# Will this change to a Trainium2 kernel pass its check?

The kernel runs 3 model parts in a row (ast, owsm, falcon3) on the 8 cores of one Trainium2 chip. It is written with Tile and Bass and kept as a source tree under src/, which a build step joins into one file. The check builds it, runs it in the instruction-level simulator with the race detector on, and compares the outputs with a reference. The source before the change passes.

## The change

~~~diff
--- a/src/ast/attend.py
+++ b/src/ast/attend.py
@@ -13,7 +13,7 @@
     for h in range(3):
         b, off, v0 = (0, Q * h, 0) if h < 2 else (1, 0, 64)
         for lo, n in Q_TILES:
-            tiles.append(Tile(a["qt"][:, b, off + lo:off + lo + n], a["kt"][:, b, :], lambda j, v0=v0: a["v"][:, j, v0:v0 + 128], n, h, lo))
+            tiles.append(Tile(a["qt"][:, b, off + lo:off + lo + n], a["kt"][:, b, :], lambda j, v0=v0: a["v"][:, j, v0:v0 + 128], n, h, lo, ready[b]))
     s.free.take(s.dve, of=["send"])
     done = []
     def finish(h, mixed, mark):
@@ -22,7 +22,6 @@
         out = sent(a)[rows, :, h // 2, :]
         done.append(s.dve.step(nc.vector.tensor_scalar(out, mixed[rows, 0:Q].rearrange("p (c t) -> p c t", c=8), project.bias(s, project.VA + h // 2, rows), None, ALU.add)))
         return done[-1]
-    s.pe.wait(*ready)
     Pipeline(s, tiles, finish).run({1: lambda: s.pe.wait(*project.values(s, relayed))})
     arrived, free = s.exchange.scatter(f"scatter_a{l}", got(a), sent(a), "R p s b t -> s p b (R t)", [done[-1]])
     s.free.give("send", free)
--- a/src/ast/config.py
+++ b/src/ast/config.py
@@ -4,5 +4,5 @@
 EXCHANGES = ["gather_a0", "scatter_a0", "gather_a1", "scatter_a1", "y0"]
 TURN_BANKS, OUT_BANKS, UP_BANKS, BIAS_BANK, WARM_BANK = (4, 5), (0, 1), (2, 3, 6, 7), 7, 6
 WARM_NORM, WARM_GATHER, WARM_SCATTER, WARM_FEED = 14, 20, 12, 8
-HOLDS = ["a0up5", "a1up5"]
+HOLDS = [("load", "a0oA"), ("load", "a0down1"), ("used", "a0up5"), ("used", "a1up5")]
 
--- a/src/ast/feed.py
+++ b/src/ast/feed.py
@@ -5,12 +5,13 @@
 from src.common.arena import T
 ACT = mybir.ActivationFunctionType
 TILES = 6
-def run(s, l, after):
+def run(s, l, after, meanwhile):
     nc, a = s.nc, s.a
     for i, b in enumerate(UP_BANKS):
         hidden.open_bank(s, b, f"a{l}b_up", 128 * TILES * i, TILES, s.rows.pick(f"a{l}b_up", T))
     warm.keep(s, TURN_BANKS[0], WARM_FEED)
     ready = norm.feed_forward(s, l, [after])
+    meanwhile()
     rhs, gelu = [a["hmine"][:, k, :] for k in range(KT)], []
     s.free.take(s.act, of=["hidt"])
     for i, b in enumerate(UP_BANKS):
--- a/src/ast/layer.py
+++ b/src/ast/layer.py
@@ -1,11 +1,15 @@
 from src.ast import attend, feed, norm, output, project
-def run(s, l, x, after, meanwhile):
+def run(s, l, x, after, others):
     got = norm.attention(s, l, x, after)
+    s.sp.wait(got)
+    others[0]()
     s.stream.release(got)
-    meanwhile()
     folded, biases = project.prepare(s, l)
     ready = project.keys_and_queries(s, l, got, folded, biases)
     arrived = attend.run(s, l, ready, project.relay(s, got))
+    if l == 0:
+        s.stream.release(arrived)
+    others[1]()
     out = output.run(s, l, arrived)
-    return feed.run(s, l, out)
+    return feed.run(s, l, out, others[2])
 
--- a/src/ast/project.py
+++ b/src/ast/project.py
@@ -8,7 +8,7 @@
 COLUMNS = {QA: ("q", 0), QB: ("q", 128), KA: ("k", 0), KB: ("k", 128), VA: ("v", 0), VB: ("v", 64)}
 PART = {"q": 0, "k": 192, "v": 384}
 def prepare(s, l):
-    w = s.stream.get(f"a{l}qkv", s.pe, s.pool)
+    w = s.stream.get(f"a{l}qkv", s.pe, s.dve)
     norm_bias = [s.cols[0].col16(f"a{l}b_a", k) for k in range(KT)]
     columns = [(f"a{l}b_{n}", lo, [w[:, k, PART[n] + lo:PART[n] + lo + 128] for k in range(KT)], norm_bias) for n, lo in COLUMNS.values()]
     _, biases = fold.bias_columns(s, BIAS_BANK, 0, columns, [s.rows.ready(), s.cols[0].ready])
@@ -20,7 +20,7 @@
     hall = a["hall"][:, :, 0:KT * T].rearrange("p c (k t) -> p c k t", k=KT)
     warm.keep(s, WARM_BANK, WARM_GATHER)
     pe.wait(folded, got)
-    half = bass.ds((s.pid % 2) * HALF, HALF)
+    half = bass.ds((s.core(pe) % 2) * HALF, HALF)
     def chain(bank, lo, rhs):
         s.free.take(pe, of=[bank])
         for k in range(KT):
@@ -35,15 +35,15 @@
         n = (128, 64)[block]
         s.act.wait(keys(kb, lo), biases)
         out = a["kt"][0:n, block, :].rearrange("p (i c) -> p i c", i=2)
-        marks.append(s.act.step(nc.scalar.activation(out, a.bank(kb[0], Q, 2)[0:n], ACT.Identity, bias=bias(s, c, slice(0, n)))))
+        copied = s.act.step(nc.scalar.activation(out, a.bank(kb[0], Q, 2)[0:n], ACT.Identity, bias=bias(s, c, slice(0, n))))
         for b in kb:
-            s.free.give(b, marks[-1])
+            s.free.give(b, copied)
         s.dve.wait(queries(qb, 128 * block), biases)
         for h in range(2 - block):
             rows = slice(64 * h, 64 * h + 64)
             out = a["qt"][rows, block, Q * h:Q * h + Q]
             done = s.dve.step(nc.vector.tensor_scalar(out, a.bank(qb, Q)[rows], bias(s, (QA, QB)[block], rows), 0.125, ALU.add, ALU.mult))
-        marks.append(done)
+        marks.append((copied, done))
         s.free.give(qb, done)
     s.stream.done(f"a{l}qkv", pe.last())
     return marks
--- a/src/common/attention.py
+++ b/src/common/attention.py
@@ -2,8 +2,8 @@
 ALU, ACT, AX = mybir.AluOpType, mybir.ActivationFunctionType, mybir.AxisListType
 SCORES, TURN, MIX = ((0, 1), (2, 3)), (4, 5), (6, 7)
 class Tile:
-    def __init__(self, q, k, v, nq, group, at, bias=None):
-        self.q, self.k, self.v, self.nq, self.group, self.at, self.bias = q, k, v, nq, group, at, bias
+    def __init__(self, q, k, v, nq, group, at, ready, bias=None):
+        self.q, self.k, self.v, self.nq, self.group, self.at, self.ready, self.bias = q, k, v, nq, group, at, ready, bias
 class Pipeline:
     def __init__(self, s, tiles, finish):
         self.s, self.nc, self.tiles, self.finish = s, s.nc, tiles, finish
@@ -16,6 +16,7 @@
         return self.s.a["prob"][0:self.tiles[t].nq, t % 3]
     def scores(self, t):
         s, nc, x = self.s, self.nc, self.tiles[t]
+        s.pe.wait(*x.ready)
         s.free.take(s.pe, of=SCORES[t % 2])
         out = s.a.bank(SCORES[t % 2][0], 320, 2)[0:x.nq]
         for i in range(2):
--- a/src/common/fold.py
+++ b/src/common/fold.py
@@ -15,9 +15,9 @@
     s.free.give(bank, done)
     return used, done
 def gains(s, out, w, columns, after):
-    g = s.pool
-    g.wait(*after)
+    v = s.dve
+    v.wait(*after)
     for k, c in enumerate(columns):
-        mark = g.step(s.nc.gpsimd.tensor_scalar(out[:, k], w[:, k], c, None, ALU.mult))
+        mark = v.step(s.nc.vector.tensor_scalar(out[:, k], w[:, k], c, None, ALU.mult))
     return mark
 
--- a/src/common/setup.py
+++ b/src/common/setup.py
@@ -15,16 +15,16 @@
         s.act.wait(s.dve.step(nc.vector.memset(a["stats"][:, c:c + 1], eps)))
     s.ident = consts.identity(s)
     s.pe.wait(consts.fill(s, s.dve, "zeros"), s.ident)
-    s.cols = [Columns(s, 0, ast_plan.columns(ins))]
-    s.rows = Rows(s, ast_plan.rows(ins, 0) + owsm_plan.rows(ins, 4), consts.fill(s, s.dve, "rows"))
+    s.cols = [Columns(s, s.act, 0, ast_plan.columns(ins))]
+    s.rows = Rows(s, ast_plan.rows(ins, 0) + owsm_plan.rows(ins, 4), consts.fill(s, s.pool, "rows"))
     return x.all()
 def rest(s):
     nc, a, ins = s.nc, s.a, s.ins
     s.act.step(nc.scalar.copy(a["x"][0:T, 0:768], a["y_bf"][0:T, 0:768]))
-    s.cols[0].turn(s.ident)
+    s.cols[0].turn(s.ident, 0)
     s.dve.wait(*[consts.fill(s, s.pool, n) for n in ("qt", "kt", "send")][-1:])
     s.act.wait(s.pool.last())
     s.flip = consts.flip(s)
-    s.cols += [Columns(s, 1, owsm_plan.columns(ins) + owsm_plan.taps(ins)), Columns(s, 2, owsm_plan.merge_taps(ins) + falcon_plan.columns(ins))]
+    s.cols += [Columns(s, s.sp, 1, owsm_plan.columns(ins) + owsm_plan.taps(ins)), Columns(s, s.sp, 2, owsm_plan.merge_taps(ins) + falcon_plan.columns(ins))]
     s.positions = owsm_plan.positions(s)
 
--- a/src/common/state.py
+++ b/src/common/state.py
@@ -7,8 +7,12 @@
         nc = tc.nc
         engines = {"pe": nc.tensor, "act": nc.scalar, "dve": nc.vector, "pool": nc.gpsimd, "sp": nc.sync}
         self.pe, self.act, self.dve, self.pool, self.sp = (Line(tc, e, n) for n, e in engines.items())
-        self.pid = nc.partition_id()
+        self.pid = {}
         self.rows = self.cols = self.stream = self.exchange = None
+    def core(self, line):
+        if line not in self.pid:
+            self.pid[line] = line.eng.partition_id()
+        return self.pid[line]
     def table(self, name):
         self.nc.scalar.preload_act_table_set(name + "_and_others")
 
--- a/src/common/stream.py
+++ b/src/common/stream.py
@@ -6,7 +6,7 @@
         self.name, self.shape, self.parts = name, shape, parts
         self.bytes = arena.size(shape, arena.BF)
 class Stream:
-    def __init__(self, tc, sp, pe, touch, pieces, first, holds):
+    def __init__(self, tc, sp, pe, touch, pieces, holds):
         self.nc, self.sp, self.pe, self.touch, self.pieces = tc.nc, sp, pe, touch, pieces
         self.lanes = [Loads(tc, f"lane{i}") for i in range(LANES)]
         self.index = {p.name: i for i, p in enumerate(pieces)}
@@ -18,10 +18,9 @@
             p.at, at = at, at + p.bytes
             p.need = max((j + 1 for j, q in live if q.at < p.at + p.bytes and p.at < q.at + q.bytes), default=0)
             live = [(j, q) for j, q in live if j >= p.need] + [(i, p)]
-        self.holds = [self.index[first]]
-        for name in holds:
-            used = self.index[name] + 1
-            self.holds.append(next(i for i, p in enumerate(pieces) if p.need > used))
+        for kind, name in holds:
+            i = self.index[name]
+            self.holds.append(i if kind == "load" else next(j for j, p in enumerate(pieces) if p.need > i + 1))
     def run(self):
         while self.next < len(self.pieces) and self.pieces[self.next].need <= len(self.used) and self.next not in self.holds[:1]:
             p, lane = self.pieces[self.next], self.lanes[self.next % LANES]
--- a/src/common/vectors.py
+++ b/src/common/vectors.py
@@ -21,26 +21,26 @@
         one = self.s.a["ident"][:, r:r + 1]
         return one if n == 1 else one.broadcast_to([P, n])
 class Columns:
-    def __init__(self, s, block, table):
+    def __init__(self, s, line, block, table):
         self.s, self.where, self.block, self.loads = s, {}, block, Loads(s.tc, f"cols{block}")
         self.rows = 0
         for names, src in table:
             k = src.shape[0]
             for i, name in enumerate(names):
                 self.where[name] = 128 * block + self.rows + i * (k // len(names))
-            self.loads.start(s.nc.scalar.dma_start(out=s.a["stage"][self.rows:self.rows + k, block, :], in_=src))
+            self.loads.start(line.eng.dma_start(out=s.a["stage"][self.rows:self.rows + k, block, :], in_=src))
             self.rows += k
         assert self.rows <= P
-    def turn(self, ident):
+    def turn(self, ident, bank):
         s, n = self.s, self.rows
-        out = s.a.bank_bf(self.block, P)[:, 0:n]
+        out = s.a.bank_bf(bank, P)[:, 0:n]
         s.pe.wait(ident, self.loads.all())
-        s.free.take(s.pe, of=[self.block])
+        s.free.take(s.pe, of=[bank])
         s.dve.wait(s.pe.step(s.nc.tensor.transpose(out, s.a["stage"][0:n, self.block, :], s.a["ident"][0:n, 0:n])))
         at = slice(128 * self.block, 128 * self.block + n)
         s.dve.step(s.nc.vector.tensor_copy(s.a["cols"][:, at], out))
         self.ready = s.dve.step(s.nc.vector.tensor_copy(s.a["cols16"][:, at], out))
-        s.free.give(self.block, self.ready)
+        s.free.give(bank, self.ready)
     def col(self, name, k):
         at = self.where[name] + k
         return self.s.a["cols"][:, at:at + 1]
--- a/src/falcon3/down.py
+++ b/src/falcon3/down.py
@@ -25,7 +25,7 @@
 def residual(s, y1, got):
     loads = Loads(s.tc, "fres")
     s.sp.wait(got)
-    loads.start(s.nc.sync.dma_start(out=s.a["fres"][0:N], in_=y1[FIRST:FIRST + N, bass.ds((s.pid % 4) * 256, 256)]))
+    loads.start(s.nc.sync.dma_start(out=s.a["fres"][0:N], in_=y1[FIRST:FIRST + N, bass.ds((s.core(s.sp) % 4) * 256, 256)]))
     return loads.all()
 def finish(s, got, res):
     nc, a, ps = s.nc, s.a, s.a.bank(SUM_BANK, 256)[0:N]
--- a/src/owsm/attend.py
+++ b/src/owsm/attend.py
@@ -11,12 +11,11 @@
     for h in range(2):
         for i in range(5):
             window = a["hankel"][:, h, 512 - 128 * i:1152 - 128 * i]
-            tiles.append(Tile(a["qt"][:, h, 128 * i:128 * i + 128], a["kt"][:, 0, :], lambda j: a["v"][:, j, 0:128], 128, 5 * h + i, 0, (a["flip"][:], window)))
+            tiles.append(Tile(a["qt"][:, h, 128 * i:128 * i + 128], a["kt"][:, 0, :], lambda j: a["v"][:, j, 0:128], 128, 5 * h + i, 0, ready, (a["flip"][:], window)))
     def finish(g, mixed, mark):
         rows, t = slice(64 * (g // 5), 64 * (g // 5) + 64), 1 + 128 * (g % 5)
         s.dve.wait(mark)
         return s.dve.step(nc.vector.tensor_scalar(a["mixn"][rows, t:t + 128], mixed[rows, 0:128], a["biases"][rows, project.V:project.V + 1], None, ALU.add))
-    s.pe.wait(*ready)
     Pipeline(s, tiles, finish).run({1: lambda: s.pe.wait(*project.values(s, relayed))} | hooks)
     m = a["mixn"][:]
     windows = bass.AP(tensor=m.tensor, offset=m.offset, ap=[list(m.ap[0]), [T, 8], [1, WIN]])
--- a/src/owsm/config.py
+++ b/src/owsm/config.py
@@ -6,5 +6,5 @@
 CONV_BANKS, LOC_BANKS, ATT_BANKS, MERGE_BANKS = (0, 1), (2, 3), (4, 5), ((6, 7), (0, 1))
 SUM_BANKS, UP_BANKS, WARM_BANK = (2, 3), (0, 1, 6, 7), 4
 WARM_NORM, WARM_MLP = 14, 8
-HOLDS = ["mup3"]
+HOLDS = [("used", "in3"), ("used", "mup3")]
 
--- a/src/owsm/edges.py
+++ b/src/owsm/edges.py
@@ -22,7 +22,7 @@
     nc, a, g = s.nc, s.a, s.pool
     g.wait(got)
     for near, side, u, t in ((0, 1, 0, 0), (2, 0, EDGE + T, WIN - 1)):
-        slot = a["edges"][:, bass.ds(s.pid + near, 1), side, :]
+        slot = a["edges"][:, bass.ds(s.core(g) + near, 1), side, :]
         e = slot[:, 0, 0:FLAG].rearrange("p (k e) -> p k e", k=8)
         g.step(nc.gpsimd.tensor_copy(a["uext"][:, :, u:u + EDGE], e[:, :, 0:EDGE]))
         g.step(nc.gpsimd.tensor_copy(a["aext"][:, :, t:t + 1], e[:, :, EDGE:EDGE + 1]))
--- a/src/owsm/layer.py
+++ b/src/owsm/layer.py
@@ -15,6 +15,7 @@
     s.dve.wait(clean)
     extended = []
     arrived = attend.run(s, [*ready, positions.all()], relayed, {6: lambda: extended.append(edges.extend(s, edges_got))})
+    s.stream.release(arrived)
     y0_home()
     loc = local.run(s, extended[0], taps)
     att = output.run(s, arrived)
--- a/src/owsm/plan.py
+++ b/src/owsm/plan.py
@@ -28,6 +28,6 @@
     loads = Loads(s.tc, "positions")
     for h in range(2):
         src = s.ins["owsm_pos_bias"][h:h + 1, :]
-        loads.start(s.nc.scalar.dma_start(out=s.a["hankel"][:, h, :], in_=bass.AP(tensor=src.tensor, offset=src.offset, ap=[[1, P], [1, 1152]])))
+        loads.start(s.nc.sync.dma_start(out=s.a["hankel"][:, h, :], in_=bass.AP(tensor=src.tensor, offset=src.offset, ap=[[1, P], [1, 1152]])))
     return loads
 
--- a/src/owsm/project.py
+++ b/src/owsm/project.py
@@ -5,15 +5,16 @@
 ALU, ACT = mybir.AluOpType, mybir.ActivationFunctionType
 Q, K, V = range(3)
 def prepare(s):
-    nc, g, w, out = s.nc, s.pool, s.stream.get("oqkv", s.pe, s.pool), s.a["wfold"]
+    nc, v, w, out = s.nc, s.dve, s.stream.get("oqkv", s.pe, s.dve), s.a["wfold"]
     norm_bias = [s.cols[1].col16("b_a", k) for k in range(KT)]
     _, biases = fold.bias_columns(s, BIAS_BANK, 0, [(f"b_{n}", 0, [w[:, i, k, :] for k in range(KT)], norm_bias) for i, n in enumerate("qkv")], [])
     by_tile = w[:].rearrange("p n k f -> p k n f")
     into = out[:, :, 0:384].rearrange("p k (n f) -> p k n f", n=3)
     mark = fold.gains(s, into, by_tile, [s.cols[1].col("g_a", k) for k in range(XT)], [])
     twins = s.a["hallk"][:, 0:KT - XT, 0:384].rearrange("p k (n f) -> p k n f", n=3)
-    g.wait(fold.gains(s, twins, by_tile[:, XT:KT], [s.cols[1].col("g_a", k) for k in range(XT, KT)], []))
-    mark = g.step(nc.gpsimd.tensor_tensor(into[:, 0:KT - XT], into[:, 0:KT - XT], twins, ALU.add))
+    v.wait(fold.gains(s, twins, by_tile[:, XT:KT], [s.cols[1].col("g_a", k) for k in range(XT, KT)], []))
+    mark = v.step(nc.vector.tensor_tensor(into[:, 0:KT - XT], into[:, 0:KT - XT], twins, ALU.add))
+    s.free.give("hallk", mark)
     return mark, biases
 def clear(s):
     g = s.pool
@@ -48,6 +49,7 @@
 def relay(s, got):
     nc, a = s.nc, s.a
     s.pool.wait(got)
+    s.free.take(s.pool, of=["hallk"])
     for i in range(2):
         src = a["hall"][:, 4 * i:4 * i + 4, 0:XT * T].rearrange("p c (k t) -> p k c t", k=XT)
         mark = s.pool.step(nc.gpsimd.tensor_copy(a["hallk"][:].rearrange("p k (c t) -> p k c t", c=C)[:, :, 4 * i:4 * i + 4], src))
--- a/src/owsm/taps.py
+++ b/src/owsm/taps.py
@@ -4,8 +4,8 @@
 PLACES = [("taps", "tap", TAPS, k, j) for k in range(8) for j in range(TAPS)] + [("mtaps", "mtap", MERGE_TAPS, k, j) for k in range(16) for j in range(MERGE_TAPS)]
 def build(s, part, parts):
     n = len(PLACES)
-    s.pool.wait(s.cols[1].ready, s.cols[2].ready)
+    s.dve.wait(s.cols[1].ready, s.cols[2].ready)
     for tile, name, m, k, j in PLACES[n * part // parts:n * (part + 1) // parts]:
-        mark = s.pool.step(s.nc.gpsimd.tensor_scalar(s.a[tile][:, m * k + j, :], s.a["ident"][:], s.cols[1 if name == "tap" else 2].col(f"{name}{j}", k), None, ALU.mult))
+        mark = s.dve.step(s.nc.vector.tensor_scalar(s.a[tile][:, m * k + j, :], s.a["ident"][:], s.cols[1 if name == "tap" else 2].col(f"{name}{j}", k), None, ALU.mult))
     return mark
 
--- a/src/schedule.py
+++ b/src/schedule.py
@@ -29,16 +29,22 @@
     def done(self):
         return self.home, 1, [self.rows[:, :]]
 def layers(s, y0):
-    mark, x, clean = setup.begin(s), s.a["y_bf"][0:T, 0:768], None
+    mark, x = setup.begin(s), s.a["y_bf"][0:T, 0:768]
+    clean, made = [], []
+    def columns():
+        for i, c in enumerate(s.cols[1:]):
+            c.turn(s.ident, ast_config.TURN_BANKS[i])
+        clean.append(edges.clear(s))
+    def diagonals(l):
+        made.append(taps.build(s, l, ast_config.LAYERS))
+    def nothing():
+        pass
     for l in range(ast_config.LAYERS):
-        mark = ast_layer.run(s, l, x, [mark], (lambda: None) if l else (lambda: setup.rest(s)))
-        if l == 0:
-            for c in s.cols[1:]:
-                c.turn(s.ident)
-            clean = edges.clear(s)
-        made, x = taps.build(s, l, 2), s.a["x"][0:T, 0:768]
+        others = [nothing if l else lambda: setup.rest(s), nothing if l else columns, lambda: diagonals(l)]
+        mark = ast_layer.run(s, l, x, [mark], others)
+        x = s.a["x"][0:T, 0:768]
     last = mark
-    return owsm_layer.run(s, mark, made, clean, s.positions, lambda: y0.send(last), y0.arrive)
+    return owsm_layer.run(s, mark, made[-1], clean[0], s.positions, lambda: y0.send(last), y0.arrive)
 def run(tc, ins, outs):
     s = State(tc, ins, outs)
     nc, a = s.nc, s.a
@@ -48,14 +54,14 @@
     with nc.allow_low_precision("bf16 matmul operands"), tc.collective(replica_groups=CORES, shared_outs=shared, sems=2 * len(names)) as handle:
         s.exchange = Exchange(s, handle, names)
         pieces = ast_plan.pieces(ins) + owsm_plan.pieces(ins) + falcon_plan.pieces(ins)
-        s.stream = Stream(tc, s.sp, s.pe, a.touch, pieces, "a0up0", ast_config.HOLDS + owsm_config.HOLDS)
+        s.stream = Stream(tc, s.sp, s.pe, a.touch, pieces, ast_config.HOLDS + owsm_config.HOLDS)
         with section(s, "layers", [y0.done()]):
             mark = layers(s, y0)
         nc.sync.dma_start(out=outs[0][:, :], in_=y0.rows[:, :])
         with section(s, "falcon", [y1.done()]):
             got = falcon_norm.send(s, mark)
             s.stream.release(got)
-            y1.send(mark)
+            y1.send(got)
             res = down.residual(s, y1.rows, y1.got)
             hid = hidden.run(s, falcon_norm.gain(s, got))
             y1.arrive()
~~~

## Review

The diff moves folds to the vector engine, splits the waits before attention, and changes the holds of the weight stream. In what order does the stream load its pieces, what do need, holds and release do, and what does get wait for?

~~~text
$ cat -n src/common/stream.py | sed -n '1,44p'
1	from src.common import arena
2	from src.common.order import Loads
3	LANES = 4
4	class Piece:
5	    def __init__(self, name, shape, parts):
6	        self.name, self.shape, self.parts = name, shape, parts
7	        self.bytes = arena.size(shape, arena.BF)
8	class Stream:
9	    def __init__(self, tc, sp, pe, touch, pieces, first, holds):
10	        self.nc, self.sp, self.pe, self.touch, self.pieces = tc.nc, sp, pe, touch, pieces
11	        self.lanes = [Loads(tc, f"lane{i}") for i in range(LANES)]
12	        self.index = {p.name: i for i, p in enumerate(pieces)}
13	        self.next, self.used, self.tile, self.landed, self.holds = 0, [], {}, {}, []
14	        at, live = arena.RING, []
15	        for i, p in enumerate(pieces):
16	            if at + p.bytes > arena.END:
17	                at = arena.RING
18	            p.at, at = at, at + p.bytes
19	            p.need = max((j + 1 for j, q in live if q.at < p.at + p.bytes and p.at < q.at + q.bytes), default=0)
20	            live = [(j, q) for j, q in live if j >= p.need] + [(i, p)]
21	        self.holds = [self.index[first]]
22	        for name in holds:
23	            used = self.index[name] + 1
24	            self.holds.append(next(i for i, p in enumerate(pieces) if p.need > used))
25	    def run(self):
26	        while self.next < len(self.pieces) and self.pieces[self.next].need <= len(self.used) and self.next not in self.holds[:1]:
27	            p, lane = self.pieces[self.next], self.lanes[self.next % LANES]
28	            self.sp.wait(lane.all(), *self.used[p.need - 1:p.need] if p.need else ())
29	            t = self.tile[p.name] = self.touch(self.nc.alloc_sbuf_tensor_at("w_" + p.name, p.shape, arena.BF, offset=p.at))
30	            for where, src in p.parts:
31	                lane.start(self.nc.sync.dma_start(out=t[where], in_=src))
32	            self.landed[p.name] = lane.all()
33	            self.next += 1
34	    def release(self, mark):
35	        self.holds.pop(0)
36	        self.sp.wait(mark)
37	        self.run()
38	    def get(self, name, *lines):
39	        for line in lines or (self.pe,):
40	            line.wait(self.landed[name])
41	        return self.touch(self.tile[name])
42	    def done(self, name, mark):
43	        self.used += [mark] * (self.index[name] + 1 - len(self.used))
44	        self.run()
~~~

The stream waits on sync for the lane and for the mark of the piece whose bytes it reuses, and it takes its ring from src/common/arena.py. Where does the arena place each tile, which tiles share bytes, and what does touch do?

~~~text
$ cat -n src/common/arena.py | sed -n '1,54p'
1	from concourse import mybir
2	BF, F32 = mybir.dt.bfloat16, mybir.dt.float32
3	BASE, END = 16512, 229344
4	P, T, C = 128, 80, 8
5	def size(shape, dtype):
6	    n = 1
7	    for d in shape[1:]:
8	        n *= d
9	    return -(-n * (2 if dtype == BF else 4) // 32) * 32
10	def plan(entries, at):
11	    out = {}
12	    for name, shape, dtype in entries:
13	        out[name] = (at, shape, dtype)
14	        at += size(shape, dtype)
15	    return out, at
16	FIXED, AT = plan([
17	    ("ident", [P, P], BF), ("flip", [P, P], BF), ("cols", [P, 384], F32), ("cols16", [P, 384], BF), ("stage", [P, 3, P], BF), ("zeros", [P, 512], BF), ("rows", [P, 3072], BF), ("stats", [P, 64], F32),
18	    ("small", [P, 64], F32), ("biases", [P, 16], F32), ("x", [P, 1024], F32), ("y_bf", [P, 1024], BF), ("xhat", [P, 1024], BF),
19	    ("xmine", [P, 8 * T], BF), ("hmine", [P, 8, T], BF), ("hall", [P, C, 8 * T], BF), ("send", [P, C, 84], BF), ("recv", [P, C * 84], BF),
20	    ("hidt", [P, 24, T], BF),
21	], BASE)
22	ATTEND, ATTEND_END = plan([
23	    ("hallk", [P, 6, C * T], BF), ("wfold", [P, 6, 576], BF), ("qt", [P, 2, 640], BF), ("kt", [P, 2, 640], BF),
24	    ("v", [P, 5, 192], BF), ("prob", [P, 3, 640], BF), ("probt", [P, 3, 5, P], BF),
25	], AT)
26	OWSM, OWSM_END = plan([
27	    ("hloc", [P, 8, T], BF), ("aext", [P, 8, 82], BF), ("u32", [P, 1024], F32), ("uext", [P, 8, 86], BF),
28	    ("edge", [P, 2, 40], BF), ("edges", [P, 10, 2, 40], BF), ("gated", [P, 8, 82], BF), ("pair", [P, 16, 82], BF),
29	    ("merged", [P, 16, T], BF), ("hankel", [P, 2, 1152], BF), ("taps", [P, 40, P], BF), ("mtaps", [P, 48, P], BF),
30	    ("valid", [P, 96], BF), ("pick", [P, 2, 96], BF), ("mixn", [P, 672], BF),
31	], ATTEND_END)
32	SETUP, _ = plan([("raw", [P, 2, P], F32)], FIXED["hidt"][0])
33	FALCON, FALCON_END = plan([
34	    ("fh", [P, 16, 96], BF), ("fsilu", [P, 2, 384], F32), ("fhid", [P, 8, 96], BF), ("fpart", [P, 2048], BF),
35	    ("fgot", [P, C, 256], BF), ("fres", [P, 256], BF), ("ffin", [P, 256], BF), ("fout", [P, C, 256], BF),
36	], ATTEND["hallk"][0])
37	assert FALCON_END <= ATTEND_END
38	RING = OWSM_END
39	PLAN = FIXED | ATTEND | OWSM | SETUP | FALCON
40	class Arena:
41	    def __init__(self, tc):
42	        self.nc = tc.nc
43	        self.slab = self.nc.alloc_sbuf_tensor("arena", [P, (END - self.nc.sbuf_base) // 2 - 64], BF)
44	        self.psum = self.nc.alloc_psum_tensor("banks", [P, 8, 512], F32)
45	        self.t = {name: self.nc.alloc_sbuf_tensor_at(name, shape, dtype, offset=at) for name, (at, shape, dtype) in PLAN.items()}
46	        self.touched = {}
47	    def __getitem__(self, name):
48	        return self.touch(self.t[name])
49	    def touch(self, tensor):
50	        return self.touched.setdefault(tensor.name, tensor)
51	    def bank(self, b, width, n=1):
52	        return self.psum[:, b:b + n, 0:width] if n > 1 else self.psum[:, b, 0:width]
53	    def bank_bf(self, b, width):
54	        return self.psum[:, b, 0:width // 2].bitcast(BF)
~~~

The stream lines import Loads from src/common/order.py. What do step, wait, last, take and give do, and can take miss a give that comes later in program order?

~~~text
$ cat -n src/common/order.py | sed -n '1,38p'
1	class Line:
2	    def __init__(self, tc, eng, name):
3	        self.eng, self.sem, self.n, self.seen = eng, tc.alloc_semaphore(name), 0, {}
4	    def step(self, inst):
5	        inst.then_inc(self.sem, 1)
6	        self.n += 1
7	        return self, self.n
8	    def last(self):
9	        return self, self.n
10	    def wait(self, *marks):
11	        for by, n in marks:
12	            if n > self.seen.get(by, 0):
13	                self.eng.wait_ge(by.sem, n)
14	                self.seen[by] = n
15	class Loads:
16	    def __init__(self, tc, name):
17	        self.sem, self.n = tc.alloc_semaphore(name), 0
18	    def start(self, dma):
19	        dma.then_inc(self.sem, 16)
20	        self.n += 16
21	    def all(self):
22	        return self, self.n
23	class Arrival:
24	    def __init__(self, handle):
25	        self.handle, self.sem, self.n = handle, handle.sem, 0
26	    def add(self, n):
27	        self.n += n
28	        return self, self.n
29	class Credits:
30	    def __init__(self):
31	        self.users = {}
32	    def take(self, *lines, of):
33	        for name in of:
34	            marks = self.users.pop(name, ())
35	            for line in lines:
36	                line.wait(*marks)
37	    def give(self, name, *marks):
38	        self.users[name] = [*self.users.get(name, ()), *marks]
~~~

Credits hold only the gives that stand earlier in emission order. Which waits do the projections of the ast layers hold, and which engine fills kt, qt and v?

~~~text
$ cat -n src/ast/project.py | sed -n '1,71p'
1	import concourse.bass as bass
2	from concourse import mybir
3	from src.ast.config import BIAS_BANK, HALF, KT, Q, WARM_BANK, WARM_GATHER
4	from src.common import fold, warm
5	from src.common.arena import C, T
6	ALU, ACT = mybir.AluOpType, mybir.ActivationFunctionType
7	QA, QB, KA, KB, VA, VB = range(6)
8	COLUMNS = {QA: ("q", 0), QB: ("q", 128), KA: ("k", 0), KB: ("k", 128), VA: ("v", 0), VB: ("v", 64)}
9	PART = {"q": 0, "k": 192, "v": 384}
10	def prepare(s, l):
11	    w = s.stream.get(f"a{l}qkv", s.pe, s.pool)
12	    norm_bias = [s.cols[0].col16(f"a{l}b_a", k) for k in range(KT)]
13	    columns = [(f"a{l}b_{n}", lo, [w[:, k, PART[n] + lo:PART[n] + lo + 128] for k in range(KT)], norm_bias) for n, lo in COLUMNS.values()]
14	    _, biases = fold.bias_columns(s, BIAS_BANK, 0, columns, [s.rows.ready(), s.cols[0].ready])
15	    return fold.gains(s, s.a["wfold"], w, [s.cols[0].col(f"a{l}g_a", k) for k in range(KT)], [s.cols[0].ready]), biases
16	def bias(s, c, rows=slice(0, 128)):
17	    return s.a["biases"][rows, c:c + 1]
18	def keys_and_queries(s, l, got, folded, biases):
19	    nc, a, pe, w = s.nc, s.a, s.pe, s.a["wfold"]
20	    hall = a["hall"][:, :, 0:KT * T].rearrange("p c (k t) -> p c k t", k=KT)
21	    warm.keep(s, WARM_BANK, WARM_GATHER)
22	    pe.wait(folded, got)
23	    half = bass.ds((s.pid % 2) * HALF, HALF)
24	    def chain(bank, lo, rhs):
25	        s.free.take(pe, of=[bank])
26	        for k in range(KT):
27	            mm = nc.tensor.matmul(a.bank(bank, Q), w[:, k, lo:lo + 128], rhs(k), start=k == 0, stop=k == KT - 1)
28	        return pe.step(mm)
29	    def keys(banks, lo):
30	        return [chain(b, lo, lambda k: hall[:, 4 * i:4 * i + 4, k, :]) for i, b in enumerate(banks)][-1]
31	    def queries(bank, lo):
32	        return chain(bank, lo, lambda k: hall[:, :, k, half])
33	    marks = []
34	    for block, c, lo, kb, qb in ((0, KA, 192, (0, 1), 2), (1, KB, 320, (4, 5), 3)):
35	        n = (128, 64)[block]
36	        s.act.wait(keys(kb, lo), biases)
37	        out = a["kt"][0:n, block, :].rearrange("p (i c) -> p i c", i=2)
38	        marks.append(s.act.step(nc.scalar.activation(out, a.bank(kb[0], Q, 2)[0:n], ACT.Identity, bias=bias(s, c, slice(0, n)))))
39	        for b in kb:
40	            s.free.give(b, marks[-1])
41	        s.dve.wait(queries(qb, 128 * block), biases)
42	        for h in range(2 - block):
43	            rows = slice(64 * h, 64 * h + 64)
44	            out = a["qt"][rows, block, Q * h:Q * h + Q]
45	            done = s.dve.step(nc.vector.tensor_scalar(out, a.bank(qb, Q)[rows], bias(s, (QA, QB)[block], rows), 0.125, ALU.add, ALU.mult))
46	        marks.append(done)
47	        s.free.give(qb, done)
48	    s.stream.done(f"a{l}qkv", pe.last())
49	    return marks
50	def relay(s, got):
51	    nc, a = s.nc, s.a
52	    s.pool.wait(got)
53	    for i in range(2):
54	        src = a["hall"][:, 4 * i:4 * i + 4, 0:KT * T].rearrange("p c (k t) -> p k c t", k=KT)
55	        mark = s.pool.step(nc.gpsimd.tensor_copy(a["hallk"][:].rearrange("p k (c t) -> p k c t", c=C)[:, :, 4 * i:4 * i + 4], src))
56	    return mark
57	def values(s, relayed):
58	    nc, a, pe, w = s.nc, s.a, s.pe, s.a["wfold"]
59	    pe.wait(relayed)
60	    marks = []
61	    for i, (b, n) in enumerate(((6, 2), (7, 2), (6, 1))):
62	        s.free.take(pe, of=[b])
63	        for j in range(n):
64	            t = 128 * (2 * i + j)
65	            for k in range(KT):
66	                mm = nc.tensor.matmul(a.bank(b, 384)[:, 192 * j:192 * j + 192], a["hallk"][:, k, t:t + 128], w[:, k, 384:576], start=k == 0, stop=k == KT - 1)
67	        line, copy = ((s.act, nc.scalar.copy), (s.dve, nc.vector.tensor_copy), (s.act, nc.scalar.copy))[i]
68	        line.wait(pe.step(mm))
69	        marks.append(line.step(copy(a["v"][:, 2 * i:2 * i + n, :].rearrange("p j c -> p (j c)"), a.bank(b, 192 * n))))
70	        s.free.give(b, marks[-1])
71	    return marks
~~~

The arena puts hallk, wfold, qt, kt, v and prob in one attention block with distinct bytes. Which waits does the owsm projection hold around wfold, hallk and the clearing of qt?

~~~text
$ cat -n src/owsm/project.py | sed -n '1,68p'
1	from concourse import mybir
2	from src.common import fold
3	from src.common.arena import C, T
4	from src.owsm.config import BIAS_BANK, KT, XT
5	ALU, ACT = mybir.AluOpType, mybir.ActivationFunctionType
6	Q, K, V = range(3)
7	def prepare(s):
8	    nc, g, w, out = s.nc, s.pool, s.stream.get("oqkv", s.pe, s.pool), s.a["wfold"]
9	    norm_bias = [s.cols[1].col16("b_a", k) for k in range(KT)]
10	    _, biases = fold.bias_columns(s, BIAS_BANK, 0, [(f"b_{n}", 0, [w[:, i, k, :] for k in range(KT)], norm_bias) for i, n in enumerate("qkv")], [])
11	    by_tile = w[:].rearrange("p n k f -> p k n f")
12	    into = out[:, :, 0:384].rearrange("p k (n f) -> p k n f", n=3)
13	    mark = fold.gains(s, into, by_tile, [s.cols[1].col("g_a", k) for k in range(XT)], [])
14	    twins = s.a["hallk"][:, 0:KT - XT, 0:384].rearrange("p k (n f) -> p k n f", n=3)
15	    g.wait(fold.gains(s, twins, by_tile[:, XT:KT], [s.cols[1].col("g_a", k) for k in range(XT, KT)], []))
16	    mark = g.step(nc.gpsimd.tensor_tensor(into[:, 0:KT - XT], into[:, 0:KT - XT], twins, ALU.add))
17	    return mark, biases
18	def clear(s):
19	    g = s.pool
20	    for h in range(2):
21	        g.wait(g.last())
22	        g.step(s.nc.gpsimd.memset(s.a["qt"][64 - 64 * h:128 - 64 * h, h, :], 0.0))
23	    g.wait(g.last())
24	    return g.last()
25	def keys_and_queries(s, got, folded, biases, cleared):
26	    nc, a, pe, w = s.nc, s.a, s.pe, s.a["wfold"]
27	    hall = a["hall"][:, :, 0:XT * T].rearrange("p c (k t) -> p c k t", k=XT)
28	    pe.wait(folded, got)
29	    done = {}
30	    for n, banks in ((K, (0, 1)), (Q, (2, 3))):
31	        for i, b in enumerate(banks):
32	            s.free.take(pe, of=[b])
33	            for k in range(XT):
34	                mm = nc.tensor.matmul(a.bank(b, 320), w[:, k, 128 * n:128 * n + 128], hall[:, 4 * i:4 * i + 4, k, :], start=k == 0, stop=k == XT - 1)
35	        done[n] = pe.step(mm)
36	    s.stream.done("oqkv", done[Q])
37	    s.act.wait(done[K], biases)
38	    out = a["kt"][:, 0, :].rearrange("p (i c) -> p i c", i=2)
39	    keys = s.act.step(nc.scalar.activation(out, a.bank(0, 320, 2), ACT.Identity, bias=a["biases"][:, K:K + 1]))
40	    s.dve.wait(done[Q], biases, cleared)
41	    for h in range(2):
42	        r = slice(64 * h, 64 * h + 64)
43	        out = a["qt"][r, h, :].rearrange("p (i c) -> p i c", i=2)
44	        queries = s.dve.step(nc.vector.tensor_scalar(out, a.bank(2, 320, 2)[r], a["biases"][r, Q:Q + 1], 0.125, ALU.add, ALU.mult))
45	    for b in range(4):
46	        s.free.give(b, keys if b < 2 else queries)
47	    return keys, queries
48	def relay(s, got):
49	    nc, a = s.nc, s.a
50	    s.pool.wait(got)
51	    for i in range(2):
52	        src = a["hall"][:, 4 * i:4 * i + 4, 0:XT * T].rearrange("p c (k t) -> p k c t", k=XT)
53	        mark = s.pool.step(nc.gpsimd.tensor_copy(a["hallk"][:].rearrange("p k (c t) -> p k c t", c=C)[:, :, 4 * i:4 * i + 4], src))
54	    return mark
55	def values(s, relayed):
56	    nc, a, pe, w = s.nc, s.a, s.pe, s.a["wfold"]
57	    pe.wait(relayed)
58	    marks = []
59	    for b, j0, n in ((6, 0, 4), (7, 4, 1)):
60	        s.free.take(pe, of=[b])
61	        for j in range(n):
62	            t = 128 * (j0 + j)
63	            for k in range(XT):
64	                mm = nc.tensor.matmul(a.bank(b, 512)[:, 128 * j:128 * j + 128], a["hallk"][:, k, t:t + 128], w[:, k, 256:384], start=k == 0, stop=k == XT - 1)
65	        s.act.wait(pe.step(mm))
66	        marks.append(s.act.step(nc.scalar.copy(a["v"][:, j0:j0 + n, 0:128], a.bank(b, 128 * n).rearrange("p (j f) -> p j f", j=n))))
67	        s.free.give(b, marks[-1])
68	    return marks
~~~

The attention tiles get a ready argument in the change, and Line.wait skips counts that the line has already seen. Where in the pipeline are scores, softmax and mixes emitted, and what does each one wait for?

~~~text
$ cat -n src/common/attention.py | sed -n '1,74p'
1	from concourse import mybir
2	ALU, ACT, AX = mybir.AluOpType, mybir.ActivationFunctionType, mybir.AxisListType
3	SCORES, TURN, MIX = ((0, 1), (2, 3)), (4, 5), (6, 7)
4	class Tile:
5	    def __init__(self, q, k, v, nq, group, at, bias=None):
6	        self.q, self.k, self.v, self.nq, self.group, self.at, self.bias = q, k, v, nq, group, at, bias
7	class Pipeline:
8	    def __init__(self, s, tiles, finish):
9	        self.s, self.nc, self.tiles, self.finish = s, s.nc, tiles, finish
10	        self.seen, self.exp, self.scaled, self.turned, self.copied, self.mixed = ([None] * len(tiles) for _ in range(6))
11	        self.root = {}
12	    def small(self, t, kind):
13	        n = self.tiles[t].nq
14	        return self.s.a["small"][0:n, 3 * t + kind:3 * t + kind + 1]
15	    def prob(self, t):
16	        return self.s.a["prob"][0:self.tiles[t].nq, t % 3]
17	    def scores(self, t):
18	        s, nc, x = self.s, self.nc, self.tiles[t]
19	        s.free.take(s.pe, of=SCORES[t % 2])
20	        out = s.a.bank(SCORES[t % 2][0], 320, 2)[0:x.nq]
21	        for i in range(2):
22	            cols = slice(320 * i, 320 * i + 320)
23	            mm = nc.tensor.matmul(out[:, i, :], x.q, x.k[:, cols], start=True, stop=x.bias is None)
24	            if x.bias is not None:
25	                mm = nc.tensor.matmul(out[:, i, :], x.bias[0], x.bias[1][:, cols], start=False, stop=True)
26	        mark = s.pe.step(mm)
27	        s.dve.wait(mark)
28	        top = s.dve.step(nc.vector.tensor_reduce(self.small(t, 0), out, AX.XY, ALU.max, negate=True))
29	        s.act.wait(top, *([self.turned[t - 3]] if t >= 3 else []))
30	        self.exp[t] = s.act.step(nc.scalar.activation(self.prob(t).rearrange("q (i r) -> q i r", i=2), out, ACT.Exp, bias=self.small(t, 0), accum_out=self.small(t, 1)))
31	        for b in SCORES[t % 2]:
32	            s.free.give(b, self.exp[t])
33	    def scale(self, t):
34	        s, nc = self.s, self.nc
35	        s.dve.wait(self.exp[t])
36	        s.dve.wait(s.dve.step(nc.vector.reciprocal(self.small(t, 2), self.small(t, 1))))
37	        self.scaled[t] = s.dve.step(nc.vector.tensor_scalar(self.prob(t), self.prob(t), self.small(t, 2), None, ALU.mult))
38	    def turn(self, t):
39	        s, nc, n, b = self.s, self.nc, self.tiles[t].nq, TURN[t % 2]
40	        s.pe.wait(self.scaled[t])
41	        s.free.take(s.pe, of=[b])
42	        out = s.a.bank_bf(b, 640).rearrange("p (j q) -> p j q", j=5)[:, :, 0:n]
43	        for j in range(5):
44	            mm = nc.tensor.transpose(out[:, j, :], self.prob(t)[:, 128 * j:128 * j + 128], s.a["ident"][0:n, 0:n])
45	        self.turned[t] = s.pe.step(mm)
46	        line = s.dve if t % 3 == 2 else s.act
47	        line.wait(self.turned[t], *([self.mixed[t - 3]] if t >= 3 else []))
48	        copy = nc.scalar.copy if line is s.act else nc.vector.tensor_copy
49	        self.copied[t] = line.step(copy(s.a["probt"][:, t % 3, :, 0:n], out))
50	        s.free.give(b, self.copied[t])
51	    def mix(self, t):
52	        s, nc, x = self.s, self.nc, self.tiles[t]
53	        b = MIX[x.group % 2]
54	        if t == 0 or self.tiles[t - 1].group != x.group:
55	            s.free.take(s.pe, of=[b])
56	        s.pe.wait(self.copied[t])
57	        for j in range(5):
58	            mm = nc.tensor.matmul(s.a.bank(b, 512)[:, x.at:x.at + x.nq], x.v(j), s.a["probt"][:, t % 3, j, 0:x.nq], start=j == 0, stop=j == 4)
59	        self.mixed[t] = s.pe.step(mm)
60	        if t + 1 == len(self.tiles) or self.tiles[t + 1].group != x.group:
61	            s.free.give(b, self.finish(x.group, s.a.bank(b, 512), self.mixed[t]))
62	    def run(self, hooks):
63	        n = len(self.tiles)
64	        for t in range(n + 3):
65	            if t < n:
66	                self.scores(t)
67	            if t in hooks:
68	                hooks[t]()
69	            if 0 <= t - 1 < n:
70	                self.scale(t - 1)
71	            if 0 <= t - 2 < n:
72	                self.turn(t - 2)
73	            if 0 <= t - 3 < n:
74	                self.mix(t - 3)
~~~

The owsm layer in the diff gains a release after attention. In what order does src/owsm/layer.py emit prepare, clear, gather, attention and the release marks?

~~~text
$ cat -n src/owsm/layer.py | sed -n '1,21p'
1	from src.owsm import attend, edges, local, merge, mlp, norm, output, project, unit
2	def run(s, after, taps, clean, positions, y0_send, y0_home):
3	    got, hloc = norm.run(s, after)
4	    s.stream.release(got)
5	    x_ready = norm.residual(s, after)
6	    folded, biases = project.prepare(s)
7	    cleared = project.clear(s)
8	    unit_marks, gate = unit.project(s, hloc)
9	    centred = unit.centre(s, unit_marks)
10	    ready = project.keys_and_queries(s, got, folded, biases, cleared)
11	    relayed = project.relay(s, got)
12	    own = unit.turn(s, centred)
13	    edges_got = edges.gather(s, [*own, gate], clean)
14	    y0_send()
15	    s.dve.wait(clean)
16	    extended = []
17	    arrived = attend.run(s, [*ready, positions.all()], relayed, {6: lambda: extended.append(edges.extend(s, edges_got))})
18	    y0_home()
19	    loc = local.run(s, extended[0], taps)
20	    att = output.run(s, arrived)
21	    return mlp.run(s, merge.run(s, att, loc, x_ready))
~~~

The owsm layer now releases the stream after its got and after arrived; the six holds of the diff face six releases. Which weight pieces do the ast layers list, in which order and of which sizes?

~~~text
$ cat -n src/ast/plan.py | sed -n '1,22p'
1	from src.ast.config import D, FF, KT, LAYERS
2	from src.common.stream import Piece
3	ALL = slice(None)
4	def pieces(ins):
5	    out = []
6	    for l in range(LAYERS):
7	        parts = [((ALL, ALL, slice(192 * i, 192 * i + 192)), ins["ast_w_" + n][l].rearrange("(k p) n -> p k n", p=128)) for i, n in enumerate("qkv")]
8	        out.append(Piece(f"a{l}qkv", [128, KT, 576], parts))
9	        wo = ins["ast_w_o"][l].rearrange("(g r) n -> r g n", g=4)
10	        out.append(Piece(f"a{l}oA", [128, 4, D], [(ALL, wo[0:128])]))
11	        out.append(Piece(f"a{l}oB", [128, 4, D], [(slice(64, 128), wo[128:192])]))
12	        up = ins["ast_w_up"][l].rearrange("(k p) n -> p k n", p=128)
13	        out += [Piece(f"a{l}up{i}", [128, KT, 512], [(ALL, up[:, :, 512 * i:512 * i + 512])]) for i in range(6)]
14	        down = ins["ast_w_down"][l].rearrange("(i k p) n -> p i k n", p=128, k=4)
15	        out += [Piece(f"a{l}down{i}", [128, 4, D], [(ALL, down[:, i])]) for i in range(6)]
16	    return out
17	def rows(ins, r):
18	    def both(n):
19	        return [f"a{l}b_{n}" for l in range(LAYERS)], ins["ast_b_" + n][:, :]
20	    return [(r, [(*both("up"), FF)]), (r + 2, [(*both(n), k) for n, k in (("q", 192), ("k", 192), ("v", 192), ("o", D), ("down", D))])]
21	def columns(ins):
22	    return [([f"a{l}{n}" for l in range(LAYERS)], ins["ast_" + n][:, :].rearrange("l (k f) -> (l k) f", f=128)) for n in ("g_a", "b_a", "g_m", "b_m")]
~~~

The ring of the stream runs from OWSM_END to END of the arena. Which pieces, names and shapes does src/owsm/plan.py list after those of the ast layers, and how does it load the positions?

~~~text
$ cat -n src/owsm/plan.py | sed -n '1,32p'
1	import concourse.bass as bass
2	from src.common.arena import P
3	from src.common.order import Loads
4	from src.common.stream import Piece
5	from src.owsm.config import MERGE_TAPS, TAPS
6	ALL = slice(None)
7	def by_columns(ins, name, key, order):
8	    src = ins["owsm_w_" + key][:, :].rearrange("(k p) n -> p k n", p=128)
9	    return [Piece(f"{name}{i}", [128, 8, 512], [(ALL, src[:, :, 512 * i:512 * i + 512])]) for i in order]
10	def by_rows(ins, name, key, order):
11	    src = ins["owsm_w_" + key][:, :].rearrange("(i k p) n -> p i k n", p=128, k=4)
12	    return [Piece(f"{name}{i}", [128, 4, 1024], [(ALL, src[:, i])]) for i in order]
13	def pieces(ins):
14	    qkv = [((ALL, i), ins["owsm_w_" + n][:, :].rearrange("(k p) n -> p k n", p=128)) for i, n in enumerate("qkv")]
15	    return (by_columns(ins, "in", "in", (2, 3, 0, 1)) + [Piece("oqkv", [128, 3, 8, 128], qkv)] + by_columns(ins, "out", "out", range(2))
16	            + by_columns(ins, "oo", "o", range(2)) + by_rows(ins, "merge", "merge", (2, 3, 0, 1)) + by_columns(ins, "mup", "mup", range(4))
17	            + by_rows(ins, "mdown", "mdown", range(4)))
18	def rows(ins, r):
19	    groups = ((("b_in", 2048), ("b_o", 1024)), (("b_mup", 2048), ("b_out", 1024)), (("b_merge", 1024), ("b_mdown", 1024), ("b_q", 128), ("b_k", 128), ("b_v", 128)))
20	    return [(r + i, [([n], ins["owsm_" + n][:].rearrange("(o n) -> o n", o=1), k) for n, k in g]) for i, g in enumerate(groups)]
21	def columns(ins):
22	    return [([n], ins["owsm_" + n][:].rearrange("(k f) -> k f", f=128)) for n in ("g_a", "b_a", "g_g", "b_g", "g_s", "b_s", "g_m", "b_m")]
23	def taps(ins):
24	    return [([f"tap{j}" for j in range(TAPS)], ins["owsm_taps"][:, :].rearrange("j (k f) -> (j k) f", f=128))]
25	def merge_taps(ins):
26	    return [([f"mtap{j}" for j in range(MERGE_TAPS)], ins["owsm_merge_taps"][:, :].rearrange("j (k f) -> (j k) f", f=128))]
27	def positions(s):
28	    loads = Loads(s.tc, "positions")
29	    for h in range(2):
30	        src = s.ins["owsm_pos_bias"][h:h + 1, :]
31	        loads.start(s.nc.scalar.dma_start(out=s.a["hankel"][:, h, :], in_=bass.AP(tensor=src.tensor, offset=src.offset, ap=[[1, P], [1, 1152]])))
32	    return loads
~~~

The ring holds 99296 bytes, and the new holds land on pieces 1, 10, 24, 37 and 44 and on one of falcon, in rising order. Release by release, each piece is loaded before its get so far. The change also replaces nc.partition_id() by a call on the engine that needs the value (pe, pool or sp), made on first use inside a section. Where does lib/ define partition_id?

~~~text
$ grep -rnE 'def partition_id|partition_id\(' lib/concourse
(library or docs, not printed)
~~~

The owsm unit comes after prepare in the layer, and the fold now runs on the vector engine. In what order does src/owsm/unit.py report in2, in3, in0 and in1 as done?

~~~text
$ cat -n src/owsm/unit.py | sed -n '1,47p'
1	from concourse import mybir
2	from src.common import hidden, norm
3	from src.common.arena import T
4	from src.owsm.config import EDGE, GATE_BANKS, KT, UNIT_BANKS, UNIT_TURN_BANKS
5	ALU, ACT = mybir.AluOpType, mybir.ActivationFunctionType
6	def project(s, hloc):
7	    nc, a = s.nc, s.a
8	    s.pe.wait(*hloc)
9	    unit, gate = [], []
10	    for i, b in enumerate(UNIT_BANKS):
11	        w = s.stream.get(f"in{2 + i}")
12	        s.free.take(s.pe, of=[b])
13	        nc.tensor.matmul(a.bank(b, 512)[0:T], s.rows.pick("b_in", T), s.rows.row("b_in", 1024 + 512 * i, 512), start=True, stop=False)
14	        for k in range(KT):
15	            mm = nc.tensor.matmul(a.bank(b, 512)[0:T], a["hloc"][:, k, :], w[:, k, :], start=False, stop=k == KT - 1)
16	        mark = s.pe.step(mm)
17	        s.stream.done(f"in{2 + i}", mark)
18	        s.act.wait(mark)
19	        unit.append(s.act.step(nc.scalar.activation(a["u32"][0:T, 512 * i:512 * i + 512], a.bank(b, 512)[0:T], ACT.Gelu_apprx_tanh)))
20	        s.free.give(b, unit[-1])
21	    for i, b in enumerate(GATE_BANKS):
22	        w = s.stream.get(f"in{i}")
23	        hidden.open_bank(s, b, "b_in", 512 * i, 4, s.rows.pick("b_in", T))
24	        mark = s.pe.step(hidden.add_tiles(s, b, 4, lambda k, m: w[:, k, 128 * m:128 * m + 128], [a["hloc"][:, k, :] for k in range(KT)]))
25	        s.stream.done(f"in{i}", mark)
26	        s.act.wait(mark)
27	        gate.append(s.act.step(nc.scalar.activation(a["aext"][:, 4 * i:4 * i + 4, 1:T + 1], a.bank(b, 320).rearrange("p (m t) -> p m t", m=4), ACT.Gelu_apprx_tanh)))
28	        s.free.give(b, gate[-1])
29	    s.table("natural_log_exp")
30	    return unit, gate[-1]
31	def centre(s, unit):
32	    u = s.a["u32"][0:T]
33	    root = norm.moments(s, [u[:, 0:512], u[:, 512:1024]], unit)
34	    return norm.centre(s, u, 1024, root)
35	def turn(s, marks):
36	    nc, a, done = s.nc, s.a, [None, None]
37	    for i, (ps, mark) in enumerate(norm.turn(s, UNIT_TURN_BANKS, KT, marks)):
38	        line = (s.dve, s.act)[i]
39	        line.wait(mark)
40	        for k in range(4):
41	            out, g, b = a["uext"][:, 4 * i + k, EDGE:EDGE + T], s.cols[1].col("g_s", 4 * i + k), s.cols[1].col("b_s", 4 * i + k)
42	            if i == 0:
43	                done[i] = s.dve.step(nc.vector.tensor_scalar(out, ps[:, k, :], g, b, ALU.mult, ALU.add))
44	            else:
45	                done[i] = s.act.step(nc.scalar.activation(out, ps[:, k, :], ACT.Identity, bias=b, scale=g))
46	        s.free.give(UNIT_TURN_BANKS[i], done[i])
47	    return done
~~~

In unit.py in2 and in3 are done before in0 and in1. In the library, the grep pointed to engine-level partition_id at line 388 of the primitives stub. Among which methods does it stand there?

~~~text
$ cat -n lib/concourse/bass_primitives_rust.pyi | sed -n '350,400p'
(library or docs, not printed)
~~~

The stub places partition_id among methods that lower operands; the class name was not in those lines, so support on each engine is likely, not shown. No hazard fires on the lines read. Does the check of the changed kernel confirm that it passes?

## Verdict

1. The change moves folds and tap diagonals from pool to dve, splits the attention wait by block, adds stream holds, moves the loads of column blocks 1 and 2 and of the positions to sp, and delays y1.send.
2. Stream: the ring has 99296 bytes. The holds fall on pieces 1, 10, 24, 37, 44 and a falcon piece, in rising order, against six releases. mup1 (44) needs in0 (32) done and is released after owsm attention, before the mlp gets it. Earlier gets find their pieces loaded. sp waits on got and arrived, which need no piece held behind them.
3. wfold and hallk: dve writes them after its waits on the PE mixes of the previous layer, which follow values. PE waits for folded before pe.last() marks qkv done. hallk twins are ordered before relay by the new credit.
4. kt and qt: tiles h 0 and 1 wait for ready[0], h 2 for ready[1]; each pair holds the act and dve marks. Banks 0 to 5 go through credits.
5. The turns of column blocks 1 and 2 take banks 4 and 5, which attention gave back.
6. Open: partition_id on single engines; the stub lists it, so it likely works. That weighs most and likely comes out harmless.

Forecast: passes.

## The check

~~~text
tile_stack_ast_owsm_falcon3.py: 43 modules, 1340 lines
Relative error of output 0 in the simulator: 3.905e-03
Relative error of output 1 in the simulator: 4.941e-03
Relative error of output 2 in the simulator: 5.732e-03
1 passed
~~~

## What the pass rests on

The check passed, as forecast. The next choice of weight is the credit on hallk, which orders the vector engine's twins of the owsm fold before pool's relay. Which lines of src/ make pool wait or step, and might one order the two without the credit?

~~~text
$ grep -rnE 's\.pool|gpsimd|"hallk"' src
src/schedule.py:27:        self.s.pool.wait(self.got)
src/schedule.py:28:        self.s.nc.gpsimd.drain().then_inc(self.home, 1)
src/common/section.py:7:        lines = (s.pe, s.act, s.dve, s.pool)
src/common/arena.py:23:    ("hallk", [P, 6, C * T], BF), ("wfold", [P, 6, 576], BF), ("qt", [P, 2, 640], BF), ("kt", [P, 2, 640], BF),
src/common/arena.py:36:], ATTEND["hallk"][0])
src/common/setup.py:19:    s.rows = Rows(s, ast_plan.rows(ins, 0) + owsm_plan.rows(ins, 4), consts.fill(s, s.pool, "rows"))
src/common/setup.py:25:    s.dve.wait(*[consts.fill(s, s.pool, n) for n in ("qt", "kt", "send")][-1:])
src/common/setup.py:26:    s.act.wait(s.pool.last())
src/common/state.py:8:        engines = {"pe": nc.tensor, "act": nc.scalar, "dve": nc.vector, "pool": nc.gpsimd, "sp": nc.sync}
src/common/consts.py:5:    nc, a, v, g = s.nc, s.a, s.dve, s.pool
src/common/consts.py:7:    made = g.step(nc.gpsimd.affine_select(out=a["raw"][:, 1, :], in_=a["raw"][:, 0, :], pattern=pattern, compare_op=ALU.is_equal, fill=0.0, base=base, channel_multiplier=1))
src/common/consts.py:15:    engine = s.nc.vector if line is s.dve else s.nc.gpsimd
src/common/exchange.py:10:        self.s.pool.wait(*after)
src/common/exchange.py:12:        return got.add(inc), sent.add(nc.gpsimd.remote_dma_broadcast_local_sem_inc)
src/common/exchange.py:18:        self.s.pool.wait(*[(e, e.n) for e in (*self.sent.values(), *self.got.values()) if e.n])
src/owsm/norm.py:37:    s.pool.wait(after)
src/owsm/norm.py:38:    s.pool.step(nc.gpsimd.tensor_copy(a["x"][0:T, 0:768], a["y_bf"][0:T, 0:768]))
src/owsm/norm.py:39:    return s.pool.step(nc.gpsimd.tensor_copy(a["x"][0:T, 768:1024], a["y_bf"][0:T, 0:256]))
src/owsm/edges.py:8:    nc, g = s.nc, s.pool
src/owsm/edges.py:9:    g.step(nc.gpsimd.memset(s.a["edges"][:], 0.0))
src/owsm/edges.py:10:    g.step(nc.gpsimd.memset(s.a["mixn"][:], 0.0))
src/owsm/edges.py:11:    g.step(nc.gpsimd.memset(s.a["valid"][:], 1.0))
src/owsm/edges.py:12:    return g.step(nc.gpsimd.memset(s.a["edge"][:], 1.0))
src/owsm/edges.py:14:    nc, a, g = s.nc, s.a, s.pool
src/owsm/edges.py:18:        g.step(nc.gpsimd.tensor_copy(e[:, :, 0:EDGE], a["uext"][:, :, u:u + EDGE]))
src/owsm/edges.py:19:        mark = g.step(nc.gpsimd.tensor_copy(e[:, :, EDGE:EDGE + 1], a["aext"][:, :, t:t + 1]))
src/owsm/edges.py:22:    nc, a, g = s.nc, s.a, s.pool
src/owsm/edges.py:27:        g.step(nc.gpsimd.tensor_copy(a["uext"][:, :, u:u + EDGE], e[:, :, 0:EDGE]))
src/owsm/edges.py:28:        g.step(nc.gpsimd.tensor_copy(a["aext"][:, :, t:t + 1], e[:, :, EDGE:EDGE + 1]))
src/owsm/edges.py:29:        mark = g.step(nc.gpsimd.tensor_copy(a["valid"][:, t:t + 1], slot[:, 0, FLAG:FLAG + 1]))
src/owsm/edges.py:32:        mark = g.step(nc.gpsimd.tensor_scalar(a["pick"][:, i, 0:WIN], a["valid"][:, 0:WIN], s.rows.pick(name, 1), None, ALU.mult))
src/owsm/project.py:14:    twins = s.a["hallk"][:, 0:KT - XT, 0:384].rearrange("p k (n f) -> p k n f", n=3)
src/owsm/project.py:17:    s.free.give("hallk", mark)
src/owsm/project.py:20:    g = s.pool
src/owsm/project.py:23:        g.step(s.nc.gpsimd.memset(s.a["qt"][64 - 64 * h:128 - 64 * h, h, :], 0.0))
src/owsm/project.py:51:    s.pool.wait(got)
src/owsm/project.py:52:    s.free.take(s.pool, of=["hallk"])
src/owsm/project.py:55:        mark = s.pool.step(nc.gpsimd.tensor_copy(a["hallk"][:].rearrange("p k (c t) -> p k c t", c=C)[:, :, 4 * i:4 * i + 4], src))
src/owsm/project.py:66:                mm = nc.tensor.matmul(a.bank(b, 512)[:, 128 * j:128 * j + 128], a["hallk"][:, k, t:t + 128], w[:, k, 256:384], start=k == 0, stop=k == XT - 1)
src/ast/project.py:52:    s.pool.wait(got)
(42 lines in all)
~~~

The wait on after in src/owsm/norm.py comes before the fold. Between the owsm fold and its relay pool waits on its own marks in clear and on got; neither stands for this core's fold on the vector engine. The credit at src/owsm/project.py line 52 is the one link. Does the check report a race on hallk once that line is gone?

In the changed kernel the vector engine writes the twins of the owsm fold into hallk and adds them into wfold, while pool copies hall into the same bytes of hallk in relay. Before the change both ran on pool, and clear, which stands between them, made pool wait for its own last mark. Line 52 of src/owsm/project.py makes pool wait for the mark of the add. Without it pool waits for got, and got does not depend on the fold, so the relay's copies and the vector engine's accesses to hallk are unordered, and the race detector should stop the run with a data race.

~~~diff
--- a/src/owsm/project.py
+++ b/src/owsm/project.py
@@ -49,7 +49,6 @@
 def relay(s, got):
     nc, a = s.nc, s.a
     s.pool.wait(got)
-    s.free.take(s.pool, of=["hallk"])
     for i in range(2):
         src = a["hall"][:, 4 * i:4 * i + 4, 0:XT * T].rearrange("p c (k t) -> p k c t", k=XT)
         mark = s.pool.step(nc.gpsimd.tensor_copy(a["hallk"][:].rearrange("p k (c t) -> p k c t", c=C)[:, :, 4 * i:4 * i + 4], src))
~~~

Data race: the race detector should raise RaceCondition in the simulator on hallk, between pool's tensor_copy in relay and the vector engine's tensor_scalar or tensor_tensor of the owsm fold. The build itself should succeed.

~~~text
tile_stack_ast_owsm_falcon3.py: 43 modules, 1339 lines
E   concourse.bass_interp.WorkerRaceCondition: Worker process crashed during simulation: 8 (exit code 1)
E   Worker 8 raised bass_rust.RaceCondition: Single-core race (core 7)
E   WRITE(timed_kernel/hallk_113) without proper synchronization with prior op READ(timed_kernel/hallk_113) which is DVE instruction #249, but this WRITE is only synchronized with DVE instructions through #234.
E   Prior Instruction I-2082 : DVE TensorTensor wait:S[dve]>=248 out=[dt.bfloat16@timed_kernel/wfold_114_set:[[3456, 128], [576, 2], [1, 384]]] in=[dt.bfloat16@timed_kernel/wfold_114_set:[[3456, 128], [576, 2], [1, 384]], dt.bfloat16@timed_kernel/hallk_113_set:[[3840, 128], [640, 2], [1, 384]]] op=AluOpType.add  update:S[dve]++1 layer=timed_kernel
E   Current Instruction I-2248 :  PL TensorCopy wait:S[collective_10_88]>=16 out=[dt.bfloat16@timed_kernel/hallk_113_set:[[3840, 128], [640, 6], [1, 320]]] in=[dt.bfloat16@timed_kernel/hall_109_set:[[5120, 128], [80, 6], [640, 4], [1, 80]]]  update:S[pool]++1 layer=timed_kernel
E   Prior READ AP: PhysicalAccessPattern(ap=[[3840, 128], [640, 2], [1, 384]], offset=0, dtype=dt.bfloat16, dynamic_ap_info=None, memref='timed_kernel/hallk_113', memsetref='timed_kernel/hallk_113_set', shape_register=None, bass_ap=None)
E   Current WRITE AP: PhysicalAccessPattern(ap=[[3840, 128], [640, 6], [1, 320]], offset=0, dtype=dt.bfloat16, dynamic_ap_info=None, memref='timed_kernel/hallk_113', memsetref='timed_kernel/hallk_113_set', shape_register=None, bass_ap=None)
E   Shadow view of prior READ:1096
E   Shadow view of current WRITE:165
E   Prior Instruction Traceback:
E     File "test_sim_stack_ast_owsm_falcon3.py", line 1161, in test_tile_stack_ast_owsm_falcon3
E       _rtest()
E     File "test_sim_stack_ast_owsm_falcon3.py", line 867, in test_tile_stack_ast_owsm_falcon3
E       _ret = tile_stack_ast_owsm_falcon3_kernel(tc, ins, outs)
E     File "src/main.py:9, in tile_stack_ast_owsm_falcon3_kernel
E       schedule__run(tc, ins, outs)
E     File "src/schedule.py:59, in schedule__run
E       mark = schedule__layers(s, y0)
E     File "src/schedule.py:47, in schedule__layers
E       return owsm_layer__run(s, mark, made[-1], clean[0], s.positions, lambda: y0.send(last), y0.arrive)
E     File "src/owsm/layer.py:6, in owsm_layer__run
E       folded, biases = owsm_project__prepare(s)
E     File "src/owsm/project.py:16, in owsm_project__prepare
E       mark = v.step(nc.vector.tensor_tensor(into[:, 0:owsm_config__KT - owsm_config__XT], into[:, 0:owsm_config__KT - owsm_config__XT], twins, owsm_project__ALU.add))
E   Current Instruction Traceback:
E     File "test_sim_stack_ast_owsm_falcon3.py", line 1161, in test_tile_stack_ast_owsm_falcon3
E       _rtest()
E     File "test_sim_stack_ast_owsm_falcon3.py", line 867, in test_tile_stack_ast_owsm_falcon3
E       _ret = tile_stack_ast_owsm_falcon3_kernel(tc, ins, outs)
E     File "src/main.py:9, in tile_stack_ast_owsm_falcon3_kernel
E       schedule__run(tc, ins, outs)
E     File "src/schedule.py:59, in schedule__run
E       mark = schedule__layers(s, y0)
E     File "src/schedule.py:47, in schedule__layers
E       return owsm_layer__run(s, mark, made[-1], clean[0], s.positions, lambda: y0.send(last), y0.arrive)
E     File "src/owsm/layer.py:11, in owsm_layer__run
E       relayed = owsm_project__relay(s, got)
E     File "src/owsm/project.py:54, in owsm_project__relay
E       mark = s.pool.step(nc.gpsimd.tensor_copy(a["hallk"][:].rearrange("p k (c t) -> p k c t", c=common_arena__C)[:, :, 4 * i:4 * i + 4], src))
E   caused by RuntimeError: in instruction I-2248: OpDebugInfo(OpDebugInfoData { op_name: None, tensorizer_id: None, filename: Some("tile_stack_ast_owsm_falcon3.py"), lineno: Some(963), bass_funcname: Some("owsm_project__relay"), kernel_name: Some("test_tile_stack_ast_owsm_falcon3:timed_kernel"), 
1 failed
~~~

## Why

In src/owsm/project.py the owsm fold now runs on the vector engine, which writes the twins into hallk and adds them into wfold, while pool's relay still copies hall into hallk. The change gives a credit on hallk after the add, and relay takes it, so pool waits for that mark. With the take removed, the run ended in RaceCondition on core 7: pool's TensorCopy write to hallk was not ordered after the DVE TensorTensor read. That run bears out this one wait; no run isolates the stream holds, the per-block ready marks, the bank choices or the other moves. Carried away: the relay's overwrite of hallk held when fold and relay both ran on pool with clear's wait between them, and held across two engines with the credit, but failed across two engines without it.

Read before the verdict: src/common/stream.py:1-44, src/common/arena.py:1-54, src/common/order.py:1-38, src/ast/project.py:1-71, src/owsm/project.py:1-68, src/common/attention.py:1-74, src/owsm/layer.py:1-21, src/ast/plan.py:1-22, src/owsm/plan.py:1-32, src/owsm/unit.py:1-47, lib/concourse/bass_primitives_rust.pyi:350-400.
